# Will this change to a Trainium2 kernel pass its check?

The kernel runs 3 model parts in a row (gemma1b, dsv2, olmo1) on the 8 cores of one Trainium2 chip. It is written with Tile and Bass and kept as a source tree under src/, which a build step joins into one file. The check builds it, runs it in the instruction-level simulator with the race detector on, and compares the outputs with a reference. The source before the change passes.

## The change

~~~diff
--- a/src/common/ffn.py
+++ b/src/common/ffn.py
@@ -1,23 +1,35 @@
 from src.common.consts import ALU
-def lift(nc, s, banks, tiles, depth, gate, up, moving, act_fn, act, hidden, columns, tick=None):
+def lift(nc, s, banks, tiles, depth, gate, up, moving, act_fn, act, hidden, columns, split=0, tick=None):
     pe, sc, dve = s.pe, s.act, s.dve
-    ring, counts = len(banks), []
+    ring, counts, fulls = 3 if split else len(banks), [], {}
+    def products(bank, at, w, m, ks):
+        for k in ks:
+            last = nc.tensor.matmul(bank[: w(m, k).shape[-1], at : at + columns], w(m, k), moving(k), start=k == 0, stop=k == depth - 1)
+        return last
+    if split:
+        for ks in (range(split), range(split, depth)):
+            for i, (m, _) in enumerate(tiles[:ring]):
+                products(banks[2 * i], 0, gate, m, ks)
+                last = products(banks[2 * i + 1], 0, up, m, ks)
+                if ks[-1] == depth - 1:
+                    fulls[i] = pe.up(last)
+                elif i == 0 and tick:
+                    tick()
     for i, (m, rows) in enumerate(tiles):
-        bank = banks[i % ring]
-        if i >= ring:
-            nc.tensor.wait_ge(dve.sem, counts[i - ring])
-        for at, w in ((0, gate), (256, up)):
-            for k in range(depth):
-                last = nc.tensor.matmul(bank[: w(m, k).shape[-1], at : at + columns], w(m, k), moving(k), start=k == 0, stop=k == depth - 1)
-                if tick and i + at + k == 0:
-                    tick()
-        full = pe.up(last)
-        nc.scalar.wait_ge(pe.sem, full)
+        wide = split and i < ring
+        bank, second = (banks[2 * i], banks[2 * i + 1]) if wide else (banks[i % ring],) * 2
+        at = 0 if wide else 256
+        if not wide:
+            if i >= ring:
+                nc.tensor.wait_ge(dve.sem, counts[i - ring])
+            products(bank, 0, gate, m, range(depth))
+            fulls[i] = pe.up(products(bank, 256, up, m, range(depth)))
+        nc.scalar.wait_ge(pe.sem, fulls[i])
         if i >= ring:
             nc.scalar.wait_ge(dve.sem, counts[i - ring])
         lit = sc.up(nc.scalar.activation(act(i % ring)[:rows, :columns], bank[:rows, :columns], act_fn))
         nc.vector.wait_ge(sc.sem, lit)
-        counts.append(dve.up(nc.vector.tensor_tensor(hidden(m), act(i % ring)[:rows, :columns], bank[:rows, 256 : 256 + columns], ALU.mult)))
+        counts.append(dve.up(nc.vector.tensor_tensor(hidden(m), act(i % ring)[:rows, :columns], second[:rows, at : at + columns], ALU.mult)))
     return counts
 def lower(nc, s, banks, outs, depth, down, hidden, ready, out, columns, view):
     pe, sc, dve = s.pe, s.act, s.dve
--- a/src/common/setup.py
+++ b/src/common/setup.py
@@ -7,6 +7,7 @@
 AT = WEIGHT + 138496
 TEMPS = {
     "grow": (AT, [128, 128], BF16),
+    "grow0": (AT + 11520, [128, 128], BF16),
     "key1": (AT + 256, [128, 8, 48], I32),
     "late": (AT + 8448, [128, 2, 384], F32),
     "own": (AT + 3328, [128, 2, 128], BF16),
@@ -24,10 +25,10 @@
     return t
 def load_first(nc, ins, c, t):
     nc.scalar.dma_start(c.ident32[:], t.tables[:, 0:128])
-    nc.scalar.preload_act_table_set(LOG_EXP)
     for name, (first, rows, _, _) in GAINS.items():
         if first < LATER:
-            nc.scalar.dma_start(t.grow[first : first + rows, :], ins[name].rearrange("(r d) -> r d", d=128))
+            dst = t.grow[first - 9 : first - 9 + rows, :] if first else t.grow0[:9, :]
+            nc.scalar.dma_start(dst, ins[name].rearrange("(r d) -> r d", d=128))
 def load_own(nc, ins, c, t, pid):
     for i, name in enumerate(("cos", "sin")):
         mine = ins["gemma1b_" + name].rearrange("(j c) d -> c j d", c=8)[bass.ds(pid, 1), :, :]
@@ -54,12 +55,19 @@
     for at, count, added, factor in [*GAINS.values(), (92, 2, 0.0, 1.0)]:
         if first <= at < last:
             dve.up(nc.vector.tensor_scalar(c.gain[:, at : at + count], got[:, at - first : at - first + count], added, factor, ALU.add, ALU.mult))
+def fill_norm(nc, lanes, arena, c, t):
+    bank = arena.banks[1]
+    with lanes.section("setup.norm", [c.ident, c.gain, t.grow0, bank]) as s:
+        rows = s.pe.up(nc.tensor.transpose(half(bank)[:, 0:9], t.grow0[:9, :], c.ident[:9, :9]))
+        nc.vector.wait_ge(s.pe.sem, rows)
+        gains(nc, s.dve, c, half(bank), 0, 9)
 def fill_first(nc, lanes, arena, c, t):
     b = arena.banks
     uses = [c.ident, c.gain, c.cos1, c.sin1, c.cosq, c.sinq, t.grow, t.own, t.query, b[0], b[2]]
     with lanes.section("setup", uses) as s:
         pe, act, dve = s.pe, s.act, s.dve
-        rows = pe.up(nc.tensor.transpose(half(b[0])[:, 0:LATER], t.grow[:LATER, :], c.ident[:LATER, :LATER]))
+        count = LATER - 9
+        rows = pe.up(nc.tensor.transpose(half(b[0])[:, 0:count], t.grow[:count, :], c.ident[:count, :count]))
         for i in range(2):
             last = nc.tensor.transpose(half(b[2])[:, 64 * i : 64 * i + 48], t.own[:48, i, :], c.ident[:48, :48])
             for k in range(2):
@@ -72,7 +80,7 @@
         nc.scalar.copy(c.cosq[:], half(b[2])[:, 128:320])
         act.up(nc.scalar.copy(c.sinq[:], half(b[2])[:, 320:512]))
         nc.vector.wait_ge(pe.sem, rows)
-        gains(nc, dve, c, half(b[0]), 0, LATER)
+        gains(nc, dve, c, half(b[0]), 9, LATER)
 def mask(nc, lanes, c, t):
     with lanes.section("setup.mask", [c.mask1, c.pos, t.key1, t.late]) as s:
         dve = s.dve
--- a/src/dsv2/attn_out.py
+++ b/src/dsv2/attn_out.py
@@ -1,9 +1,9 @@
 from src.common import ffn, norms
 from src.common.consts import ALU, SILU, gain
-from src.dsv2.config import GEMMA_TILES as G, OWN, TILES
+from src.dsv2.config import GEMMA_TILES as G, OWN, SPLIT, TILES
 def run(env, m):
     nc, lanes, c, b = env.nc, env.lanes, env.c, env.banks
-    uses = [m.sums, m.x1, m.sq, m.xg, m.rs, m.h, c.y0t, c.ident, c.ones, c.gain, c.eps, b[6], b[7]]
+    uses = [m.sums, m.x1, m.sq, m.xg, m.rs, m.h0, m.h1, c.y0t, c.ident, c.ones, c.gain, c.eps, b[6], b[7]]
     with lanes.section("dsv2.attn_out", uses) as s:
         pe, act, dve = s.pe, s.act, s.dve
         full = ffn.fold(nc, pe, c.ident, b[7], lambda r: m.sums[:, r, :, :], TILES * OWN, env.stream.tick)
@@ -22,5 +22,7 @@
         nc.scalar.preload_act_table_set(SILU)
         nc.vector.wait_ge(act.sem, root)
         nc.vector.wait_ge(dve.sem, xg)
-        dve.up(nc.vector.tensor_tensor(m.h[:], m.xg[:], norms.over_tiles(m.rs[:], TILES), ALU.mult))
+        for i, out in enumerate((m.h0, m.h1)):
+            mine = m.xg[:, SPLIT * i : SPLIT * i + SPLIT, :]
+            s.free(dve, dve.up(nc.vector.tensor_tensor(out[:], mine, norms.over_tiles(m.rs[:], SPLIT), ALU.mult)), out)
 
--- a/src/dsv2/config.py
+++ b/src/dsv2/config.py
@@ -1,4 +1,5 @@
 WIDTH, TILES, OWN = 2048, 16, 32
+SPLIT = 8
 GEMMA_TILES = 9
 HEADS, NOPE, ROPE = 2, 128, 64
 LATENT_TILES = 4
--- a/src/dsv2/entry.py
+++ b/src/dsv2/entry.py
@@ -1,9 +1,9 @@
 from src.common import norms
 from src.common.consts import ALU, gain
-from src.dsv2.config import GEMMA_TILES as G, OWN, TILES
+from src.dsv2.config import GEMMA_TILES as G, OWN, SPLIT, TILES
 def run(env, m):
     nc, lanes, c, b = env.nc, env.lanes, env.c, env.banks
-    with lanes.section("dsv2.entry", [c.y0t, m.sq, m.xg, m.rs, m.h, c.ones, c.gain, c.eps, b[7]]) as s:
+    with lanes.section("dsv2.entry", [c.y0t, m.sq, m.xg, m.rs, m.h0, m.h1, c.ones, c.gain, c.eps, b[7]]) as s:
         pe, act, dve = s.pe, s.act, s.dve
         g = gain(c, "dsv2_g_a")
         x = c.y0t[:, :, :OWN]
@@ -15,5 +15,7 @@
         root = norms.root(nc, s, m.rs[:], b[7][:, :OWN], c.eps[:, 2:3], (pe, total))
         nc.vector.wait_ge(act.sem, root)
         nc.vector.wait_ge(dve.sem, xg)
-        dve.up(nc.vector.tensor_tensor(m.h[:], m.xg[:], norms.over_tiles(m.rs[:], TILES), ALU.mult))
+        for i, out in enumerate((m.h0, m.h1)):
+            mine = m.xg[:, SPLIT * i : SPLIT * i + SPLIT, :]
+            s.free(dve, dve.up(nc.vector.tensor_tensor(out[:], mine, norms.over_tiles(m.rs[:], SPLIT), ALU.mult)), out)
 
--- a/src/dsv2/ffn.py
+++ b/src/dsv2/ffn.py
@@ -1,42 +1,47 @@
 from src.common import ffn
 from src.common.consts import ACT, LOG_EXP
-from src.dsv2.config import FIRST, HIDDEN_ROWS, OWN, TILES
+from src.dsv2.config import FIRST, HIDDEN_ROWS, OWN, SPLIT, TILES
 TILES_ROWS = list(enumerate(HIDDEN_ROWS))
 def prepare(env, m):
     for t in (m.gate, m.up):
         env.nc.gpsimd.memset(t[:, 16 * 684 :], 0.0)
 def prepare_lower(env, m):
     env.nc.gpsimd.memset(m.down[:, 5, :], 0.0)
-def _lift(nc, s, m, banks, tiles, hid, a, z, tick=None):
+def _lift(nc, s, m, banks, tiles, hid, a, z, split=0, tick=None):
     return ffn.lift(
         nc, s, banks, tiles, TILES,
         lambda i, k: m.gate[:, 684 * k + 128 * i : 684 * k + 128 * i + 128],
         lambda i, k: m.up[:, 684 * k + 128 * i : 684 * k + 128 * i + 128],
-        lambda k: m.hall2[:, :, k, a:z],
-        ACT.Silu, lambda i: m.act[:, i, :], lambda i: hid[: HIDDEN_ROWS[i], i, :], 8 * (z - a), tick,
+        lambda k: (m.hall20, m.hall21)[k // SPLIT][:, :, k % SPLIT, a:z],
+        ACT.Silu, lambda i: m.act[:, i, :], lambda i: hid[: HIDDEN_ROWS[i], i, :], 8 * (z - a), split, tick,
     )
-def _lower(nc, s, m, banks, outs, hid, part, ready, columns):
+def _lower(nc, s, m, banks, outs, hid, out, ready, columns):
     ffn.lower(
         nc, s, banks, outs, 6,
         lambda n, k: m.down[:, k, 128 * n : 128 * n + 128],
         lambda k: hid[:, k, :], ready,
-        lambda n: part[:, :, n, :], columns, lambda bank: bank.rearrange("p (c t) -> p c t", c=8),
+        out, columns, lambda bank: bank.rearrange("p (c t) -> p c t", c=8),
     )
-def first(env, m):
+def lift(env, m):
     nc, b = env.nc, env.banks
-    with env.lanes.section("dsv2.ffn", [m.hall2, m.gate, m.up, m.down, m.act, m.hida, m.hidb, m.parta, *b[:7]]) as s:
+    with env.lanes.section("dsv2.lift", [m.hall20, m.hall21, m.gate, m.up, m.act, m.hida, m.hidb, *b[:6]]) as s:
         nc.vector.memset(m.hida[:, 5, :], 0.0)
         clear = s.dve.up(nc.vector.memset(m.hidb[:, 5, :], 0.0))
         nc.vector.wait_ge(s.dve.sem, clear)
-        ready = _lift(nc, s, m, b[0:3], TILES_ROWS, m.hida, 0, FIRST, env.stream.tick)
+        _lift(nc, s, m, b[0:6], TILES_ROWS, m.hida, 0, FIRST, SPLIT, env.stream.tick)
         nc.scalar.preload_act_table_set(LOG_EXP)
-        _lower(nc, s, m, b[3:7], range(TILES), m.hida, m.parta, ready, 8 * FIRST)
+def lower(env, m):
+    nc, b = env.nc, env.banks
+    with env.lanes.section("dsv2.lower", [m.hida, m.down, m.parta, *b[3:7]]) as s:
+        _lower(nc, s, m, b[3:7], range(TILES), m.hida, lambda n: m.parta[:, :, n, :], (), 8 * FIRST)
 def lift_piece(env, m, first, last):
     nc, b = env.nc, env.banks
-    with env.lanes.section("dsv2.lift", [m.hall2, m.gate, m.up, m.act, m.hidb, *b[5 : 5 + min(3, last - first)]]) as s:
+    with env.lanes.section("dsv2.lift", [m.hall20, m.hall21, m.gate, m.up, m.act, m.hidb, *b[5 : 5 + min(3, last - first)]]) as s:
         _lift(nc, s, m, b[5:8], TILES_ROWS[first:last], m.hidb, FIRST, OWN)
 def lower_piece(env, m, first, last):
     nc, b = env.nc, env.banks
-    with env.lanes.section("dsv2.lower", [m.hidb, m.down, m.partb, *b[5 : 5 + min(3, last - first)]]) as s:
-        _lower(nc, s, m, b[5:8], range(first, last), m.hidb, m.partb, (), 8 * (OWN - FIRST))
+    half = first // SPLIT
+    part = (m.partb0, m.partb1)[half]
+    with env.lanes.section("dsv2.lower", [m.hidb, m.down, part, *b[5 : 5 + min(3, last - first)]]) as s:
+        _lower(nc, s, m, b[5:8], range(first, last), m.hidb, lambda n: part[:, :, n - SPLIT * half, :], (), 8 * (OWN - FIRST))
 
--- a/src/dsv2/fold.py
+++ b/src/dsv2/fold.py
@@ -1,14 +1,17 @@
 from src.common import ffn
 from src.common.consts import ALU
-from src.dsv2.config import FIRST, OWN, TILES
-def run(env, m, second):
-    nc, lanes, c, b = env.nc, env.lanes, env.c, env.banks
-    a, z = (FIRST, OWN) if second else (0, FIRST)
-    t = z - a
-    sums = m.sumsb if second else m.sumsa
-    with lanes.section("dsv2.fold", [sums, m.x1, m.y1t, c.ident, b[7]]) as s:
-        full = ffn.fold(nc, s.pe, c.ident, b[7], lambda r: sums[:, r, :, :], TILES * t, None if second else env.stream.tick)
-        y = b[7][:, : TILES * t].rearrange("p (n t) -> p n t", n=TILES)
+from src.dsv2.config import FIRST, OWN, SPLIT, TILES
+def _run(env, m, name, sums, tiles, a, z, bank, tick=None):
+    nc, c = env.nc, env.c
+    t, n = z - a, tiles.stop - tiles.start
+    with env.lanes.section(name, [sums, m.x1, m.y1t, c.ident, bank]) as s:
+        full = ffn.fold(nc, s.pe, c.ident, bank, lambda r: sums[:, r, :, :], n * t, tick)
+        y = bank[:, : n * t].rearrange("p (n t) -> p n t", n=n)
         nc.vector.wait_ge(s.pe.sem, full)
-        s.dve.up(nc.vector.tensor_tensor(m.y1t[:, :, a:z], y, m.x1[:, :, a:z], ALU.add))
+        s.dve.up(nc.vector.tensor_tensor(m.y1t[:, tiles, a:z], y, m.x1[:, tiles, a:z], ALU.add))
+def first(env, m):
+    _run(env, m, "dsv2.fold", m.sumsa, slice(0, TILES), 0, FIRST, env.banks[7], env.stream.tick)
+def second(env, m, half):
+    tiles = slice(SPLIT * half, SPLIT * half + SPLIT)
+    _run(env, m, "dsv2.fold", (m.sumsb0, m.sumsb1)[half], tiles, FIRST, OWN, env.banks[half])
 
--- a/src/dsv2/latent.py
+++ b/src/dsv2/latent.py
@@ -1,15 +1,15 @@
 from src.common import norms
 from src.common.consts import ALU, gain
-from src.dsv2.config import LATENT_TILES as L, OWN, TILES
+from src.dsv2.config import LATENT_TILES as L, OWN, SPLIT, TILES
 def run(env, m):
     nc, lanes, c, b = env.nc, env.lanes, env.c, env.banks
-    uses = [m.h, m.wkv, m.wkr, m.lat, m.latg, m.lsq, m.lrs, c.ones, c.gain, c.eps, b[5], b[6]]
+    uses = [m.h0, m.h1, m.wkv, m.wkr, m.lat, m.latg, m.lsq, m.lrs, c.ones, c.gain, c.eps, b[5], b[6]]
     with lanes.section("dsv2.latent", uses) as s:
         pe, act, dve = s.pe, s.act, s.dve
         for n in range(L + 1):
             for k in range(TILES):
                 w = m.wkv[:, k, 128 * n : 128 * n + 128] if n < L else m.wkr[:, k, :]
-                last = nc.tensor.matmul(b[5][:, OWN * n : OWN * n + OWN], w, m.h[:, k, :], start=k == 0, stop=k == TILES - 1)
+                last = nc.tensor.matmul(b[5][:, OWN * n : OWN * n + OWN], w, (m.h0, m.h1)[k // SPLIT][:, k % SPLIT, :], start=k == 0, stop=k == TILES - 1)
         down = pe.up(last)
         y = b[5][:, : L * OWN].rearrange("p (n t) -> p n t", n=L)
         nc.scalar.wait_ge(pe.sem, down)
--- a/src/dsv2/output.py
+++ b/src/dsv2/output.py
@@ -1,12 +1,15 @@
 from src.common import leave
 from src.common.arena import BF16
-from src.dsv2.config import OWN, TILES, WIDTH
-def rows(env, m):
-    c, b = env.c, env.banks
-    with env.lanes.section("dsv2.rows", [m.y1t, c.ident, m.nat, b[4], b[5]]) as s:
-        leave.rows(env.nc, s, b[4:6], c.ident, lambda k: m.y1t[:, k, :], OWN, TILES, m.nat)
-def buffer(env):
-    return env.nc.dram_tensor("y1_all", [8, OWN, WIDTH], BF16)
+from src.dsv2.config import OWN, SPLIT
+HALF = 128 * SPLIT
+def rows(env, m, half):
+    c, bank, nat = env.c, env.banks[2 + half], (m.nat0, m.nat1)[half]
+    with env.lanes.section("dsv2.rows", [m.y1t, c.ident, nat, bank]) as s:
+        leave.rows(env.nc, s, [bank], c.ident, lambda k: m.y1t[:, SPLIT * half + k, :], OWN, SPLIT, nat)
+def buffers(env):
+    return [env.nc.dram_tensor(f"y1_all{half}", [8, OWN, HALF], BF16) for half in range(2)]
 def store(env, every, out):
-    env.nc.sync.dma_start(out.rearrange("(j c) d -> c j d", c=8), every[:, :, :])
+    rows = out.rearrange("(j c) (s d) -> s c j d", c=8, s=2)
+    for half in range(2):
+        env.nc.sync.dma_start(rows[half], every[half][:, :, :])
 
--- a/src/dsv2/plan.py
+++ b/src/dsv2/plan.py
@@ -9,11 +9,13 @@
     "up": (W, [128, 11040], BF16),
     "down": (W + 22080, [128, 6, 2048], BF16),
     "wkr": (A + 25152, [128, 16, 128], BF16),
-    "hall": (W + 138496, [128, 8, 16, 32], BF16),
+    "hall0": (W + 138496, [128, 8, 8, 32], BF16),
+    "hall1": (W + 142592, [128, 8, 8, 32], BF16),
     "xg": (A + 13280, [128, 16, 32], F32),
     "sq": (A + 15328, [128, 16, 32], BF16),
     "lv": (A + 13280, [128, 4, 256], BF16),
-    "h": (A + 16352, [128, 16, 32], BF16),
+    "h0": (A + 16352, [128, 8, 32], BF16),
+    "h1": (A + 16864, [128, 8, 32], BF16),
     "rs": (A + 17376, [128, 32], F32),
     "lat": (A + 17504, [128, 5, 32], BF16),
     "latg": (A + 17824, [128, 4, 32], F32),
@@ -34,15 +36,19 @@
     "part": (A + 37088, [128, 8, 16, 32], BF16),
     "sums": (A + 22848, [128, 8, 16, 32], BF16),
     "x1": (A + 32480, [128, 16, 32], F32),
-    "hall2": (A + 3328, [128, 8, 16, 32], BF16),
+    "hall20": (A + 3328, [128, 8, 8, 32], BF16),
+    "hall21": (A + 7424, [128, 8, 8, 32], BF16),
     "act": (A + 34560, [128, 3, 208], F32),
     "hida": (A + 19744, [128, 6, 48], BF16),
     "hidb": (A, [128, 6, 208], BF16),
     "parta": (A + 23232, [128, 8, 16, 6], BF16),
     "sumsa": (A + 24768, [128, 8, 16, 6], BF16),
-    "partb": (A + 37920, [128, 8, 16, 26], BF16),
-    "sumsb": (A + 44576, [128, 8, 16, 26], BF16),
+    "partb0": (A + 37920, [128, 8, 8, 26], BF16),
+    "partb1": (A + 41248, [128, 8, 8, 26], BF16),
+    "sumsb0": (A + 44576, [128, 8, 8, 26], BF16),
+    "sumsb1": (A + 47904, [128, 8, 8, 26], BF16),
     "y1t": (A + 51232, [128, 16, 32], BF16),
-    "nat": (A + 37088, [128, 2048], BF16),
+    "nat0": (A + 23232, [128, 1024], BF16),
+    "nat1": (A + 20736, [128, 1024], BF16),
 }
 
--- a/src/dsv2/queries.py
+++ b/src/dsv2/queries.py
@@ -1,17 +1,20 @@
 from src.common.consts import ACT, ALU
-from src.dsv2.config import SCALE, TILES
+from src.dsv2.config import SCALE, SPLIT, TILES
 def run(env, m):
     nc, lanes, c, b = env.nc, env.lanes, env.c, env.banks
-    with lanes.section("dsv2.queries", [m.hall, m.wq, m.wqr, m.q, m.t, c.turn32, c.cos2, c.sin2, *b[:4]]) as s:
+    with lanes.section("dsv2.queries", [m.hall0, m.hall1, m.wq, m.wqr, m.q, m.t, c.turn32, c.cos2, c.sin2, *b[:4]]) as s:
         pe, act, dve = s.pe, s.act, s.dve
         full = {}
-        for n in (2, 0, 1):
-            for k in range(TILES):
-                w = m.wqr[:, k, :] if n == 2 else m.wq[:, k, 192 * n : 192 * n + 128]
-                last = nc.tensor.matmul(b[n][:, :256], w, m.hall[:, :, k, :], start=k == 0, stop=k == TILES - 1)
-                if n == 2 and k == 0:
+        for i, hall in enumerate((m.hall0, m.hall1)):
+            for n in (2, 0, 1):
+                for j in range(SPLIT):
+                    k = SPLIT * i + j
+                    w = m.wqr[:, k, :] if n == 2 else m.wq[:, k, 192 * n : 192 * n + 128]
+                    last = nc.tensor.matmul(b[n][:, :256], w, hall[:, :, j, :], start=k == 0, stop=k == TILES - 1)
+                if i:
+                    full[n] = pe.up(last)
+                elif n == 2:
                     env.stream.tick()
-            full[n] = pe.up(last)
         for n in (2, 0, 1):
             nc.scalar.wait_ge(pe.sem, full[n])
             got = act.up(nc.scalar.activation(m.q[:, n, :], b[n][:, :256], ACT.Copy, scale=SCALE))
--- a/src/gemma1b/attn_out.py
+++ b/src/gemma1b/attn_out.py
@@ -1,9 +1,9 @@
 from src.common.consts import ALU, GELU, gain
 from src.common import norms
-from src.gemma1b.config import HEADS, OWN, TILES, TURN
+from src.gemma1b.config import HEADS, OWN, SPLIT, TILES, TURN
 def run(env, m):
     nc, lanes, c, b = env.nc, env.lanes, env.c, env.banks
-    uses = [m.ysums, c.ident, m.sq, m.xg, m.rs, m.t, m.xt, m.x1, m.h2, c.ones, c.gain, c.eps, b[6], b[7], b[5]]
+    uses = [m.ysums, c.ident, m.sq, m.xg, m.rs, m.t, m.xt, m.x1, m.h20, m.h21, c.ones, c.gain, c.eps, b[6], b[7], b[5]]
     with lanes.section("gemma.attn_out", uses) as s:
         pe, act, dve = s.pe, s.act, s.dve
         for i in range(2):
@@ -38,5 +38,7 @@
         nc.scalar.preload_act_table_set(GELU)
         nc.vector.wait_ge(act.sem, root)
         nc.vector.wait_ge(dve.sem, xg)
-        dve.up(nc.vector.tensor_tensor(m.h2[:], m.xg[:], norms.over_tiles(m.rs[:], TILES), ALU.mult))
+        for a, z in ((0, SPLIT), (SPLIT, TILES)):
+            out = m.h21 if a else m.h20
+            s.free(dve, dve.up(nc.vector.tensor_tensor(out[:], m.xg[:, a:z, :], norms.over_tiles(m.rs[:], z - a), ALU.mult)), out)
 
--- a/src/gemma1b/config.py
+++ b/src/gemma1b/config.py
@@ -1,6 +1,7 @@
 TOKENS, WIDTH, TILES = 384, 1152, 9
 HEADS, HEAD = 4, 256
 OWN = 48
+SPLIT = 5
 FIRST = 32
 HIDDEN = 864
 HIDDEN_TILES = [(m * 128, min(128, HIDDEN - m * 128)) for m in range(7)]
--- a/src/gemma1b/ffn.py
+++ b/src/gemma1b/ffn.py
@@ -1,16 +1,16 @@
 from src.common import ffn
 from src.common.consts import ACT, GELU, LOG_EXP
-from src.gemma1b.config import FIRST, HIDDEN_TILES, OWN, TILES
+from src.gemma1b.config import FIRST, HIDDEN_TILES, OWN, SPLIT, TILES
 TILES_ROWS = [(i, rows) for i, (_, rows) in enumerate(HIDDEN_TILES)]
 AT = [at for at, _ in HIDDEN_TILES]
 ROWS = [rows for _, rows in HIDDEN_TILES]
-def _lift(nc, s, m, banks, tiles, hid, a, z, tick=None):
+def _lift(nc, s, m, banks, tiles, hid, a, z, split=0, tick=None):
     return ffn.lift(
         nc, s, banks, tiles, TILES,
         lambda i, k: m.gate[:, k, AT[i] : AT[i] + ROWS[i]],
         lambda i, k: m.up[:, k, AT[i] : AT[i] + ROWS[i]],
-        lambda k: m.hall[:, :, k, a:z],
-        ACT.Gelu_apprx_tanh, lambda i: m.act[:, i, :], lambda i: hid[: ROWS[i], i, :], 8 * (z - a), tick,
+        lambda k: m.hall0[:, :, k, a:z] if k < SPLIT else m.hall1[:, :, k - SPLIT, a:z],
+        ACT.Gelu_apprx_tanh, lambda i: m.act[:, i, :], lambda i: hid[: ROWS[i], i, :], 8 * (z - a), split, tick,
     )
 def _lower(nc, s, m, banks, outs, hid, part, ready, columns):
     ffn.lower(
@@ -21,8 +21,8 @@
     )
 def lift(env, m):
     nc, lanes, b = env.nc, env.lanes, env.banks
-    with lanes.section("gemma.lift", [m.hall, m.gate, m.up, m.act, m.hida, *b[:3]]) as s:
-        _lift(nc, s, m, b[0:3], TILES_ROWS, m.hida, 0, FIRST, env.stream.tick)
+    with lanes.section("gemma.lift", [m.hall0, m.hall1, m.gate, m.up, m.act, m.hida, *b[:6]]) as s:
+        _lift(nc, s, m, b[0:6], TILES_ROWS, m.hida, 0, FIRST, SPLIT, env.stream.tick)
         nc.scalar.preload_act_table_set(LOG_EXP)
 def lower(env, m):
     nc, lanes, b = env.nc, env.lanes, env.banks
@@ -30,7 +30,7 @@
         _lower(nc, s, m, b[3:7], range(TILES), m.hida, m.parta, (), 8 * FIRST)
 def lift_piece(env, m, first, last):
     nc, lanes, b = env.nc, env.lanes, env.banks
-    with lanes.section("gemma.lift", [m.hall, m.gate, m.up, m.act, m.hidb, *b[: min(3, last - first)]]) as s:
+    with lanes.section("gemma.lift", [m.hall0, m.hall1, m.gate, m.up, m.act, m.hidb, *b[: min(3, last - first)]]) as s:
         _lift(nc, s, m, b[0:3], TILES_ROWS[first:last], m.hidb, FIRST, OWN)
 def lower_piece(env, m, first, last):
     nc, lanes, b = env.nc, env.lanes, env.banks
--- a/src/gemma1b/plan.py
+++ b/src/gemma1b/plan.py
@@ -34,9 +34,11 @@
     "yhead": (A + 15168, [128, 8, 9, 24], BF16),
     "ysums": (A + 49792, [128, 8, 9, 24], BF16),
     "t": (A + 30208, [128, 9, 48], F32),
-    "h2": (A + 31936, [128, 9, 48], BF16),
+    "h20": (A + 31936, [128, 5, 48], BF16),
+    "h21": (A + 32416, [128, 4, 48], BF16),
     "x1": (A + 45280, [128, 9, 48], F32),
-    "hall": (A + 32800, [128, 8, 9, 48], BF16),
+    "hall0": (A + 32800, [128, 8, 5, 48], BF16),
+    "hall1": (A + 36640, [128, 8, 4, 48], BF16),
     "act": (A, [128, 3, 256], F32),
     "hida": (A + 3072, [128, 7, 256], BF16),
     "hidb": (A + 52096, [128, 7, 128], BF16),
--- a/src/schedule.py
+++ b/src/schedule.py
@@ -45,10 +45,11 @@
         gemma_ffn(env, g, d)
         dsv2_attention(env, d, g, o)
         dsv2_out(env, d, g, o)
-        d_ffn.first(env, d)
+        d_ffn.lift(env, d)
         env.stream.gate()
         more = o_layer.loads(env, o)
-        env.stream.batch(*more["qkv"][1:])
+        env.stream.batch(*more["qkv"])
+        d_ffn.lower(env, d)
         tail(env, g, d, o, outs, more)
 def gemma_attention(env, g, d, t):
     nc, tc, stream = env.nc, env.tc, env.stream
@@ -58,11 +59,13 @@
     setup.load_own(nc, env.ins, env.c, t, pid)
     *first, wo = g_layer.attention_loads(env, g)
     stream.run(first)
-    with Round(tc, [g.hq[:], g.kvall[:], g.ysums[:], g.hall[:]]) as r:
+    nc.scalar.preload_act_table_set(LOG_EXP)
+    with Round(tc, [g.hq[:], g.kvall[:], g.ysums[:], g.hall0[:], g.hall1[:]]) as r:
         g_entry.root(env, g)
-        setup.fill_first(nc, env.lanes, env.arena, env.c, t)
+        setup.fill_norm(nc, env.lanes, env.arena, env.c, t)
         g_entry.run(env, g)
         r.scatter(0, g.hmine[:])
+        setup.fill_first(nc, env.lanes, env.arena, env.c, t)
         g_keys.run(env, g)
         r.gather(1, g.kvo[:])
         setup.load_rest(nc, env.ins, env.c, t)
@@ -78,7 +81,8 @@
         stream.gate()
         more = d_layer.attention_loads(env, d)
         stream.batch(*more["w_o"], *more["w_lift"])
-        r.gather(3, g.h2[:])
+        r.gather(3, g.h20[:])
+        r.gather(4, g.h21[:])
         setup.fill_rest(nc, env.lanes, env.arena, env.c, t)
 def gemma_ffn(env, g, d):
     stream = env.stream
@@ -94,7 +98,7 @@
 def dsv2_attention(env, d, g, o):
     nc, tc, stream = env.nc, env.tc, env.stream
     more = d_layer.lift_loads(env, d)
-    with Round(tc, [g.sumsa[:], d.hall[:], d.latall[:]]) as r:
+    with Round(tc, [g.sumsa[:], d.hall0[:], d.hall1[:], d.latall[:]]) as r:
         r.scatter(0, g.parta[:])
         d_layer.pack(env, d)
         nc.scalar.preload_act_table_set(GELU)
@@ -104,9 +108,10 @@
         stream.gate()
         stream.batch(*more[2:4])
         d_entry.run(env, d)
-        r.gather(1, d.h[:])
+        r.gather(1, d.h0[:])
+        r.gather(2, d.h1[:])
         d_latent.run(env, d)
-        r.gather(2, d.lat[:])
+        r.gather(3, d.lat[:])
         nc.scalar.preload_act_table_set(GELU)
         g_ffn.lift_piece(env, g, 3, 7)
         nc.scalar.preload_act_table_set(LOG_EXP)
@@ -115,58 +120,65 @@
         stream.batch(*more[4:])
         d_ffn.prepare_lower(env, d)
         stream.batch(*d_layer.lower_loads(env, d))
-        stream.batch(*o_layer.loads(env, o)["k0"])
-        stream.batch(*o_layer.loads(env, o)["k1"])
         d_keys.run(env, d)
     d_scores.run(env, d)
     d_mix.run(env, d)
 def dsv2_out(env, d, g, o):
-    with Round(env.tc, [d.sums[:], d.hall2[:], g.sumsb[:]]) as r:
+    more = o_layer.loads(env, o)
+    with Round(env.tc, [d.sums[:], d.hall20[:], d.hall21[:], g.sumsb[:]]) as r:
         r.scatter(0, d.part[:])
         g_ffn.lower_piece(env, g, 0, 9)
-        r.scatter(2, g.partb[:])
-        o_cache.run(env, o, 0, 16)
+        r.scatter(3, g.partb[:])
         d_attn_out.run(env, d)
         env.stream.gate()
-        env.stream.batch(*o_layer.loads(env, o)["qkv"][:1])
-        r.gather(1, d.h[:])
-        o_cache.run(env, o, 16, 56)
+        env.stream.batch(*more["k0"])
+        r.gather(1, d.h0[:])
+        r.gather(2, d.h1[:])
+        env.stream.batch(*more["k1"])
+        o_cache.run(env, o, 0, 40)
         g_fold.run(env, g, second=True)
 def tail(env, g, d, o, outs, more):
     nc, tc, stream = env.nc, env.tc, env.stream
-    y0, y1, y2 = g_output.buffer(env), d_output.buffer(env), o_output.buffer(env)
-    with Round(tc, [d.sumsa[:], o.hall[:], o.mixall[:], d.sumsb[:], o.res[:], y0[:], y1[:], y2[:]]) as r:
+    y0, y1, y2 = g_output.buffer(env), d_output.buffers(env), o_output.buffer(env)
+    into = [d.sumsa[:], o.hall[:], o.mixall[:], d.sumsb0[:], d.sumsb1[:], o.res[:], y0[:], y1[0][:], y1[1][:], y2[:]]
+    with Round(tc, into) as r:
         r.scatter(0, d.parta[:])
         nc.scalar.preload_act_table_set(SILU)
         d_ffn.lift_piece(env, d, 0, 2)
         nc.scalar.preload_act_table_set(LOG_EXP)
-        d_fold.run(env, d, second=False)
+        d_fold.first(env, d)
         stream.gate()
         stream.batch(*more["v"])
         stream.batch(*more["wo"])
         o_entry.run(env, o, d.y1t)
         r.gather(1, o.h[:])
-        r.scatter(4, d.y1t[:, :, 0:6].rearrange("p (s n) t -> p s n t", s=8))
+        r.scatter(5, d.y1t[:, :, 0:6].rearrange("p (s n) t -> p s n t", s=8))
         g_output.rows(env, g)
-        r.to_rank0(5, g.nat[:48, :])
+        r.to_rank0(6, g.nat[:48, :])
         on_rank0(tc, lambda: g_output.store(env, y0, outs[0]))
         nc.scalar.preload_act_table_set(SILU)
         d_ffn.lift_piece(env, d, 2, 6)
         nc.scalar.preload_act_table_set(LOG_EXP)
         o_token.run(env, o)
-        o_cache.run(env, o, 56, 96)
         o_output.residual(env, o)
-        d_ffn.lower_piece(env, d, 0, 16)
-        r.scatter(3, d.partb[:])
+        o_cache.run(env, o, 40, 96)
+        d_ffn.lower_piece(env, d, 0, 8)
+        r.scatter(3, d.partb0[:])
         o_scores.products(env, o)
         o_scores.weights(env, o)
+        d_ffn.lower_piece(env, d, 8, 12)
         o_scores.flip(env, o)
         o_mix.run(env, o)
         r.gather(2, o.mix[:])
-        d_fold.run(env, d, second=True)
-        d_output.rows(env, d)
-        r.to_rank0(6, d.nat[:32, :])
+        d_ffn.lower_piece(env, d, 12, 16)
+        r.scatter(4, d.partb1[:])
+        d_fold.second(env, d, 0)
+        d_output.rows(env, d, 0)
+        r.to_rank0(7, d.nat0[:32, :])
         o_output.project(env, o)
-        r.to_rank0(7, o.y[:48, :])
-        on_rank0(tc, lambda: (d_output.store(env, y1, outs[1]), o_output.store(env, y2, outs[2])))
+        r.to_rank0(9, o.y[:48, :])
+        d_fold.second(env, d, 1)
+        d_output.rows(env, d, 1)
+        r.to_rank0(8, d.nat1[:32, :])
+        on_rank0(tc, lambda: (o_output.store(env, y2, outs[2]), d_output.store(env, y1, outs[1])))
 
~~~

## Review

The diff calls s.free(dve, ..., out) in src/dsv2/entry.py and src/dsv2/attn_out.py, after which h0 is gathered while h1 may still be written. Where are free, section, Round, scatter, gather, to_rank0 and on_rank0 defined in src/, and which lines call free?

~~~text
$ grep -rnE 'def (free|section|scatter|gather|to_rank0|on_rank0|tick|gate|batch|run)\b|class |\.free\(' src
src/olmo1/mix.py:3:def run(env, m):
src/olmo1/cache.py:3:def run(env, m, first=0, last=PAIRS, banks=(6, 7)):
src/olmo1/token.py:3:def run(env, m):
src/olmo1/entry.py:4:def run(env, m, x):
src/gemma1b/mix.py:4:def run(env, m):
src/gemma1b/queries.py:4:def run(env, m):
src/gemma1b/fold.py:4:def run(env, m, second):
src/gemma1b/scores.py:5:def run(env, m):
src/gemma1b/attn_out.py:4:def run(env, m):
src/gemma1b/entry.py:28:def run(env, m):
src/gemma1b/keys.py:4:def run(env, m):
src/schedule.py:36:def run(tc, ins, outs, stack):
src/common/arena.py:5:class Arena:
src/common/stream.py:1:class Stream:
src/common/stream.py:7:    def tick(self):
src/common/stream.py:10:    def gate(self):
src/common/stream.py:12:    def batch(self, *loads):
src/common/stream.py:22:    def run(self, batches):
src/common/order.py:2:class Line:
src/common/order.py:9:class Section:
src/common/order.py:19:    def free(self, line, count, *tensors):
src/common/order.py:29:class Lanes:
src/common/order.py:34:    def section(self, name, uses):
src/common/env.py:5:class Env:
src/common/exchange.py:4:class Round:
src/common/exchange.py:16:    def gather(self, i, mine, pattern="R p n t -> S p R n t"):
src/common/exchange.py:18:    def scatter(self, i, mine, pattern="R p S n t -> S p R n t"):
src/common/exchange.py:20:    def to_rank0(self, i, mine):
src/common/exchange.py:36:def on_rank0(tc, body):
src/dsv2/latent.py:4:def run(env, m):
src/dsv2/mix.py:4:def run(env, m):
src/dsv2/queries.py:3:def run(env, m):
src/dsv2/fold.py:4:def run(env, m, second):
src/dsv2/scores.py:3:def run(env, m):
src/dsv2/attn_out.py:4:def run(env, m):
src/dsv2/entry.py:4:def run(env, m):
src/dsv2/keys.py:3:def run(env, m):
src/build.py:43:class Module:
src/build.py:112:            self.edit(n.lineno, line.index(n.name.encode(), line.index(b"class " if isinstance(n, ast.ClassDef) else b"def ", n.col_offset) + 4), n.name, self.prefix + n.name)
~~~

The grep placed Section.free at src/common/order.py line 19, Lanes.section at line 34, and Round at src/common/exchange.py line 4. Those lines did not show their bodies. How do free and section hand a tile to the next section or to a gather, and what releases a tile at a section's end?

~~~text
$ cat -n src/common/order.py | sed -n '1,70p'
1	ENGINES = ("pe", "act", "dve", "pool")
2	class Line:
3	    def __init__(self, sem):
4	        self.sem, self.n = sem, 0
5	    def up(self, ins):
6	        ins.then_inc(self.sem, 1)
7	        self.n += 1
8	        return self.n
9	class Section:
10	    def __init__(self, tc, name, sems, uses):
11	        self.tc, self.name, self.uses, self.done = tc, name, list(uses), {}
12	        self.lines = {e: Line(sems[e]) for e in ENGINES}
13	        self.early = set()
14	    def __enter__(self):
15	        self.pe, self.act, self.dve, self.pool = (self.lines[e] for e in ENGINES)
16	        self.ctx = self.tc.tile_critical(name=self.name, done=self.done)
17	        self.ctx.__enter__()
18	        return self
19	    def free(self, line, count, *tensors):
20	        self.done.setdefault((line.sem, count), []).extend(t[:] for t in tensors)
21	        self.early |= {id(t) for t in tensors}
22	    def __exit__(self, *exc):
23	        if exc[0] is None:
24	            last = [t[:] for t in self.uses if id(t) not in self.early]
25	            for line in self.lines.values():
26	                if line.n:
27	                    self.done.setdefault((line.sem, line.n), []).extend(last)
28	        return self.ctx.__exit__(*exc)
29	class Lanes:
30	    RING = 4
31	    def __init__(self, tc):
32	        self.tc, self.turn = tc, 0
33	        self.sets = [{e: tc.alloc_semaphore(f"lane_{e}{i}") for e in ENGINES} for i in range(self.RING)]
34	    def section(self, name, uses):
35	        sems = self.sets[self.turn % self.RING]
36	        self.turn += 1
37	        return Section(self.tc, name, sems, uses)
~~~

The grep named gather, scatter and to_rank0 at src/common/exchange.py lines 16 to 20. The diff gives these calls new round indices, with to_rank0(9) ahead of to_rank0(8) in the tail. What do the indices select, and are there limits or an order on them?

~~~text
$ cat -n src/common/exchange.py | sed -n '1,50p'
1	from concourse import mybir
2	from concourse.libnrt import get_dma_mask_from_physical, logical_to_physical_core_id, PhysicalAddress
3	CHIP = [list(range(8))]
4	class Round:
5	    def __init__(self, tc, into):
6	        self.tc, self.into = tc, into
7	    def __enter__(self):
8	        self.ctx = self.tc.collective(replica_groups=CHIP, shared_outs=self.into, sems=len(self.into))
9	        self.cc = self.ctx.__enter__()
10	        return self
11	    def __exit__(self, *exc):
12	        return self.ctx.__exit__(*exc)
13	    def _send(self, i, mine, **how):
14	        count = self.cc.remote_dma_broadcast_einops(self.into[i], mine, remote_sem=self.cc.sems[i], **how)
15	        self.cc.wait_inc(self.cc.sems[i], count, acquire=[self.into[i]])
16	    def gather(self, i, mine, pattern="R p n t -> S p R n t"):
17	        self._send(i, mine, repeat=pattern)
18	    def scatter(self, i, mine, pattern="R p S n t -> S p R n t"):
19	        self._send(i, mine, rearrange=pattern)
20	    def to_rank0(self, i, mine):
21	        tc, cc, every = self.tc, self.cc, self.into[i]
22	        tc.nc.sync.dma_start(every[0], mine)
23	        for arm in tc.SwitchCoreId(engines=[mybir.EngineType.Pool], n=128):
24	            rank = arm.logical % 8
25	            if rank:
26	                pid, rid, mask = _route(arm, 0)
27	                cc.remote_dma(every[rank], mine, remote_sem=cc.sems[i], pid=pid, routing_id=rid, dma_engine_mask=mask)
28	            else:
29	                phys = [logical_to_physical_core_id(arm.logical + r, arm.node_id_4) for r in range(8)]
30	                total = sum(get_dma_mask_from_physical(p, phys[0]).bit_count() for p in phys[1:])
31	                cc.wait_inc(cc.sems[i], total, acquire=[every])
32	def _route(arm, rank):
33	    phys = logical_to_physical_core_id(arm.logical - arm.logical % 8 + rank, arm.node_id_4)
34	    to = PhysicalAddress.from_phys(phys, node_id=arm.node_id_4)
35	    return to.pnc, to.rid, get_dma_mask_from_physical(int(arm) % 128, phys)
36	def on_rank0(tc, body):
37	    for arm in tc.SwitchCoreId(engines=[mybir.EngineType.SP], n=128):
38	        if arm.logical % 8 == 0:
39	            body()
~~~

Section.free moves a tile to one (semaphore, count) key, and exchange.py lines 14 and 15 pair index i of into with semaphore i. No index order showed. Hazards named: tiles placed in src/dsv2/plan.py, grow0, lift banks, the ring of four lanes, later stream loads. Which tiles does src/dsv2/plan.py, a file of the diff, set beside nat0, nat1, hall20 and sumsb0?

~~~text
$ cat -n src/dsv2/plan.py | sed -n '1,60p'
1	from src.common.arena import BF16, F32, WEIGHT as W, WORK as A
2	TABLE = {
3	    "wkv": (W + 69312, [128, 16, 576], BF16),
4	    "wq": (W + 87744, [128, 16, 384], BF16),
5	    "wqr": (W + 100032, [128, 16, 128], BF16),
6	    "lift": (W + 104128, [128, 4, 512], BF16),
7	    "wo": (W + 108224, [128, 2, 2048], BF16),
8	    "gate": (W + 116416, [128, 11040], BF16),
9	    "up": (W, [128, 11040], BF16),
10	    "down": (W + 22080, [128, 6, 2048], BF16),
11	    "wkr": (A + 25152, [128, 16, 128], BF16),
12	    "hall": (W + 138496, [128, 8, 16, 32], BF16),
13	    "xg": (A + 13280, [128, 16, 32], F32),
14	    "sq": (A + 15328, [128, 16, 32], BF16),
15	    "lv": (A + 13280, [128, 4, 256], BF16),
16	    "h": (A + 16352, [128, 16, 32], BF16),
17	    "rs": (A + 17376, [128, 32], F32),
18	    "lat": (A + 17504, [128, 5, 32], BF16),
19	    "latg": (A + 17824, [128, 4, 32], F32),
20	    "lsq": (A + 18336, [128, 4, 32], BF16),
21	    "lrs": (A + 18592, [128, 32], F32),
22	    "mix": (A + 18720, [128, 2, 256], BF16),
23	    "latall": (A + 29920, [128, 8, 5, 32], BF16),
24	    "q": (A + 32480, [128, 3, 256], BF16),
25	    "kn": (A + 34016, [128, 2, 256], BF16),
26	    "kr": (A + 35040, [128, 2, 256], BF16),
27	    "v": (A + 36064, [128, 2, 256], BF16),
28	    "t": (A + 47008, [128, 2, 256], F32),
29	    "sm": (W + 146688, [128, 4, 256], F32),
30	    "st": (A + 53888, [128, 16], F32),
31	    "p": (W + 138496, [128, 4, 256], BF16),
32	    "inv": (W + 140544, [128, 2, 256], F32),
33	    "pt": (W + 144640, [128, 2, 2, 256], BF16),
34	    "part": (A + 37088, [128, 8, 16, 32], BF16),
35	    "sums": (A + 22848, [128, 8, 16, 32], BF16),
36	    "x1": (A + 32480, [128, 16, 32], F32),
37	    "hall2": (A + 3328, [128, 8, 16, 32], BF16),
38	    "act": (A + 34560, [128, 3, 208], F32),
39	    "hida": (A + 19744, [128, 6, 48], BF16),
40	    "hidb": (A, [128, 6, 208], BF16),
41	    "parta": (A + 23232, [128, 8, 16, 6], BF16),
42	    "sumsa": (A + 24768, [128, 8, 16, 6], BF16),
43	    "partb": (A + 37920, [128, 8, 16, 26], BF16),
44	    "sumsb": (A + 44576, [128, 8, 16, 26], BF16),
45	    "y1t": (A + 51232, [128, 16, 32], BF16),
46	    "nat": (A + 37088, [128, 2048], BF16),
47	}
~~~

The table gave parta A+23232 to 24768 and sumsa A+24768 to 26304, of which nat0 (A+23232 to 25280) covers the first whole and the second in part; hida is A+19744 to 20320, below nat1 at A+20736. The setup hunk adds grow0 at AT+11520. What do setup's TEMPS, LATER, GAINS and load_rest, beside that hunk, place and fill?

~~~text
$ cat -n src/common/setup.py | sed -n '1,80p'
1	import numpy as np
2	from concourse import bass, mybir
3	from src.common.arena import BF16, F32, WEIGHT, half
4	from src.common.consts import ALU, FAR, GAINS, LATER, LOG_EXP, ROWS
5	from src.common import tables
6	I32 = mybir.dt.int32
7	AT = WEIGHT + 138496
8	TEMPS = {
9	    "grow": (AT, [128, 128], BF16),
10	    "key1": (AT + 256, [128, 8, 48], I32),
11	    "late": (AT + 8448, [128, 2, 384], F32),
12	    "own": (AT + 3328, [128, 2, 128], BF16),
13	    "query": (AT + 7424, [128, 2, 2, 128], BF16),
14	    "turns": (AT + 3840, [128, 256], F32),
15	    "grow2": (AT + 4864, [128, 128], BF16),
16	    "key2": (AT + 5120, [128, 8, 32], I32),
17	    "cs2": (AT + 6144, [128, 2, 2, 32], BF16),
18	    "cs2r": (AT + 6400, [128, 2, 2, 4, 32], BF16),
19	}
20	def place(nc, arena):
21	    t = arena.lay("setup", TEMPS)
22	    t.tables = nc.inline_tensor(np.concatenate([tables.identity(), tables.quarter_turn(32), tables.quarter_turn(64)], axis=1), "tables32")
23	    t.where = nc.inline_tensor(tables.positions(), "positions32")
24	    return t
25	def load_first(nc, ins, c, t):
26	    nc.scalar.dma_start(c.ident32[:], t.tables[:, 0:128])
27	    nc.scalar.preload_act_table_set(LOG_EXP)
28	    for name, (first, rows, _, _) in GAINS.items():
29	        if first < LATER:
30	            nc.scalar.dma_start(t.grow[first : first + rows, :], ins[name].rearrange("(r d) -> r d", d=128))
31	def load_own(nc, ins, c, t, pid):
32	    for i, name in enumerate(("cos", "sin")):
33	        mine = ins["gemma1b_" + name].rearrange("(j c) d -> c j d", c=8)[bass.ds(pid, 1), :, :]
34	        nc.sync.dma_start(t.own[:48, i, :], mine.rearrange("o j d -> (o j) d"))
35	        tiles = ins["gemma1b_" + name].rearrange("(s k p) d -> s p k d", s=2, p=96)
36	        nc.sync.dma_start(t.query[:96, i, :, :], tiles[bass.ds(pid % 2, 1), :, :, :].rearrange("o p k d -> (o p) k d"))
37	    nc.sync.dma_start(c.pos[:, 2:6], t.where[:, bass.ds(pid * 4 + 2, 4)])
38	def load_rest(nc, ins, c, t):
39	    nc.gpsimd.iota(t.key1[:], [[1, 8], [8, 48]], base=0, channel_multiplier=0)
40	    nc.gpsimd.dma_start(t.turns[:], t.tables[:, 128:384])
41	    nc.gpsimd.dma_start(c.pos[:, 0:2], t.where[:, 0:2])
42	    for name, (first, rows, _, _) in GAINS.items():
43	        if first >= LATER:
44	            at = first - LATER
45	            nc.gpsimd.dma_start(t.grow2[at : at + rows, :], ins[name].rearrange("(r d) -> r d", d=128))
46	    for row, name in ((92, "olmo1_cos"), (93, "olmo1_sin")):
47	        for at in (0, 64):
48	            nc.gpsimd.dma_start(t.grow2[row - LATER : row - LATER + 1, at : at + 64], ins[name][:, :])
49	    for i, name in enumerate(("cos", "sin")):
50	        tiles = ins["dsv2_" + name].rearrange("(j q c) d -> c j q d", q=2, c=4)
51	        for k in range(4):
52	            nc.gpsimd.dma_start(t.cs2[32 * k : 32 * k + 32, i, :, :], tiles[k, :, :, :])
53	def gains(nc, dve, c, got, first, last):
54	    for at, count, added, factor in [*GAINS.values(), (92, 2, 0.0, 1.0)]:
55	        if first <= at < last:
56	            dve.up(nc.vector.tensor_scalar(c.gain[:, at : at + count], got[:, at - first : at - first + count], added, factor, ALU.add, ALU.mult))
57	def fill_first(nc, lanes, arena, c, t):
58	    b = arena.banks
59	    uses = [c.ident, c.gain, c.cos1, c.sin1, c.cosq, c.sinq, t.grow, t.own, t.query, b[0], b[2]]
60	    with lanes.section("setup", uses) as s:
61	        pe, act, dve = s.pe, s.act, s.dve
62	        rows = pe.up(nc.tensor.transpose(half(b[0])[:, 0:LATER], t.grow[:LATER, :], c.ident[:LATER, :LATER]))
63	        for i in range(2):
64	            last = nc.tensor.transpose(half(b[2])[:, 64 * i : 64 * i + 48], t.own[:48, i, :], c.ident[:48, :48])
65	            for k in range(2):
66	                at = 128 + 192 * i + 96 * k
67	                last = nc.tensor.transpose(half(b[2])[:, at : at + 96], t.query[:96, i, k, :], c.ident[:96, :96])
68	        own = pe.up(last)
69	        nc.scalar.wait_ge(pe.sem, own)
70	        nc.scalar.copy(c.cos1[:], half(b[2])[:, 0:48])
71	        nc.scalar.copy(c.sin1[:], half(b[2])[:, 64:112])
72	        nc.scalar.copy(c.cosq[:], half(b[2])[:, 128:320])
73	        act.up(nc.scalar.copy(c.sinq[:], half(b[2])[:, 320:512]))
74	        nc.vector.wait_ge(pe.sem, rows)
75	        gains(nc, dve, c, half(b[0]), 0, LATER)
76	def mask(nc, lanes, c, t):
77	    with lanes.section("setup.mask", [c.mask1, c.pos, t.key1, t.late]) as s:
78	        dve = s.dve
79	        key = t.key1[:].rearrange("p c j -> p (c j)")
80	        for g in range(2):
~~~

setup.py showed late ending at AT+11520 (8448 plus 2*384*4), so grow0 meets no other TEMPS tile; AT is WEIGHT+138496. Named hazards still open: other plans at those bytes, and olmo loads moved after d_ffn.lift while down and gate live. Which plan entries in src/olmo1 sit on W or A offsets?

~~~text
$ grep -rnE '^    "[a-z0-9_]+": \(\(?[WA] ?\+|^    "[a-z0-9_]+": \([WA],|GAINS|^LATER|^WEIGHT|^WORK|^    "(gemma|dsv2|olmo)[a-z0-9_]*": \(|^PAIRS|^W |^A ' src/olmo1
src/olmo1/config.py:3:PAIRS = HEADS * SEQS
src/olmo1/plan.py:3:    "k": (W + 71232, [128, 96, 128], BF16),
src/olmo1/plan.py:4:    "v": (W + 46656, [128, 96, 128], BF16),
src/olmo1/plan.py:5:    "wq": (W + 95808, [128, 16, 256], BF16),
src/olmo1/plan.py:6:    "wk": (W + 104000, [128, 16, 256], BF16),
src/olmo1/plan.py:7:    "wv": (W + 138496, [128, 16, 256], BF16),
src/olmo1/plan.py:8:    "wo0": (W + 112192, [128, 8, 256], BF16),
src/olmo1/plan.py:9:    "wo1": (W + 146688, [128, 8, 256], BF16),
src/olmo1/plan.py:10:    "mean": (A + 11520, [128, 6], F32),
src/olmo1/plan.py:11:    "cen": (A + 11552, [128, 16, 6], F32),
src/olmo1/plan.py:12:    "cg": (A + 11936, [128, 16, 6], F32),
src/olmo1/plan.py:13:    "sq": (A + 12320, [128, 16, 6], BF16),
src/olmo1/plan.py:14:    "rs": (A + 12512, [128, 8], F32),
src/olmo1/plan.py:15:    "h": (A + 12544, [128, 16, 6], BF16),
src/olmo1/plan.py:16:    "hall": (A + 13280, [128, 8, 16, 6], BF16),
src/olmo1/plan.py:17:    "qk": (A + 14816, [128, 192], BF16),
src/olmo1/plan.py:18:    "turned": (A + 15200, [128, 192], F32),
src/olmo1/plan.py:19:    "qr": (A + 15968, [128, 192], BF16),
src/olmo1/plan.py:20:    "vt": (A + 16352, [128, 96], F32),
src/olmo1/plan.py:21:    "prod": (A + 16736, [128, 96], F32),
src/olmo1/plan.py:22:    "s": (A + 17120, [128, 96], F32),
src/olmo1/plan.py:23:    "st": (A + 17504, [128, 16], F32),
src/olmo1/plan.py:24:    "p": (A + 17568, [128, 128], BF16),
src/olmo1/plan.py:25:    "inv": (A + 17824, [128, 96], F32),
src/olmo1/plan.py:26:    "pt": (A + 18336, [128, 96], BF16),
src/olmo1/plan.py:27:    "new": (A + 18528, [128, 128], F32),
src/olmo1/plan.py:28:    "t": (A + 19040, [128, 96], F32),
src/olmo1/plan.py:29:    "mix": (A + 19424, [128, 2, 48], BF16),
src/olmo1/plan.py:30:    "mixall": (A + 52256, [128, 8, 2, 48], BF16),
src/olmo1/plan.py:31:    "res": (A + 30400, [128, 8, 2, 6], BF16),
src/olmo1/plan.py:32:    "resp": (A + 30592, [128, 2, 48], BF16),
src/olmo1/plan.py:33:    "x": (A + 30784, [128, 256], BF16),
src/olmo1/plan.py:34:    "y": (A + 31296, [128, 256], BF16),
~~~

That grep showed olmo1 qkv at W+95808 to 112192 and W+138496 to 146688, clear of gate (W+116416 to 138496), up (W to 22080) and down (W+22080 to 46656); its olmo tiles leave A+20736 to 22784 empty. GAINS and sizes lie outside src/olmo1. Which tiles does src/gemma1b/plan.py, a file of the diff, set near W+150016, A+20736 and A+23232?

~~~text
$ cat -n src/gemma1b/plan.py | sed -n '1,60p'
1	from src.common.arena import BF16, F32, WEIGHT as W, WORK as A
2	TABLE = {
3	    "wk": (W, [128, 9, 256], BF16),
4	    "wv": (W + 4608, [128, 9, 256], BF16),
5	    "wq": (W + 9216, [128, 9, 256], BF16),
6	    "wo": (W + 13824, [128, 2, 1152], BF16),
7	    "gate": (W + 22080, [128, 9, 864], BF16),
8	    "up": (W + 37632, [128, 9, 864], BF16),
9	    "down": (W + 53184, [128, 7, 1152], BF16),
10	    "xo": (A, [128, 1152], BF16),
11	    "xt": (A + 2304, [128, 9, 48], F32),
12	    "sq": (A + 4032, [128, 9, 48], BF16),
13	    "xg": (A + 4896, [128, 9, 48], F32),
14	    "rs": (A + 49600, [128, 48], F32),
15	    "kprod": (A + 6624, [128, 4, 48], F32),
16	    "ksq": (A + 7392, [128, 2, 48], BF16),
17	    "krs": (A + 7584, [128, 48], F32),
18	    "kvo": (A + 7776, [128, 4, 48], BF16),
19	    "kvall": (A + 8160, [128, 8, 4, 48], BF16),
20	    "hmine": (A + 11232, [128, 8, 9, 24], BF16),
21	    "hq": (A + 39712, [128, 8, 9, 24], BF16),
22	    "vt": (A + 47008, [128, 2, 384], BF16),
23	    "v": (A + 43168, [128, 3, 256], BF16),
24	    "qprod": (A + 15168, [128, 4, 192], F32),
25	    "qsq": (A + 18240, [128, 2, 192], BF16),
26	    "qrs": (A + 19008, [128, 192], F32),
27	    "qt": (A + 19776, [128, 2, 192], BF16),
28	    "sm": (A + 20544, [128, 2, 384], F32),
29	    "p": (A + 23616, [128, 2, 384], BF16),
30	    "inv": (A + 25152, [128, 192], F32),
31	    "pt": (A + 28224, [128, 3, 192], BF16),
32	    "st": (A + 29376, [128, 16], F32),
33	    "mix": (A + 29440, [128, 2, 192], BF16),
34	    "yhead": (A + 15168, [128, 8, 9, 24], BF16),
35	    "ysums": (A + 49792, [128, 8, 9, 24], BF16),
36	    "t": (A + 30208, [128, 9, 48], F32),
37	    "h2": (A + 31936, [128, 9, 48], BF16),
38	    "x1": (A + 45280, [128, 9, 48], F32),
39	    "hall": (A + 32800, [128, 8, 9, 48], BF16),
40	    "act": (A, [128, 3, 256], F32),
41	    "hida": (A + 3072, [128, 7, 256], BF16),
42	    "hidb": (A + 52096, [128, 7, 128], BF16),
43	    "parta": (A + 6912, [128, 8, 9, 32], BF16),
44	    "partb": (A, [128, 8, 9, 16], BF16),
45	    "sumsa": (A + 20544, [128, 8, 9, 32], BF16),
46	    "sumsb": (A + 49792, [128, 8, 9, 16], BF16),
47	    "fold": (A + 11520, [128, 9, 32], F32),
48	    "fsq": (A + 12672, [128, 9, 32], BF16),
49	    "nat": (A + 26304, [128, 1152], BF16),
50	}
~~~

The gemma plan tops out at W+69312 in the weight part (down, W+53184 plus 7*1152*2), so grow0 meets no gemma weight; by A+20736 and A+23232 lie gemma sm, p, sumsa, whose sections end before the tail only likely. How do stream.tick, gate and batch work, since the lift and queries hunks move the tick and schedule.py moves batches?

~~~text
$ cat -n src/common/stream.py | sed -n '1,40p'
1	class Stream:
2	    DEPTH = 8
3	    def __init__(self, tc):
4	        self.tc, self.turn = tc, 0
5	        self.sems = [tc.alloc_semaphore(f"stream{i}") for i in range(self.DEPTH)]
6	        self.pace, self.ticks, self.need = tc.alloc_semaphore("pace"), 0, 0
7	    def tick(self):
8	        self.tc.nc.tensor.nop().then_inc(self.pace, 1)
9	        self.ticks += 1
10	    def gate(self):
11	        self.need = self.ticks
12	    def batch(self, *loads):
13	        sem = self.sems[self.turn % self.DEPTH]
14	        tensors = list({id(load[0]): load[0] for load in loads}.values())
15	        with self.tc.tile_critical(name=f"load{self.turn}", done={(sem, 16 * len(loads)): [t[:] for t in tensors]}):
16	            if self.need:
17	                self.tc.nc.sync.wait_ge(self.pace, self.need)
18	                self.need = 0
19	            for tensor, source, *dst in loads:
20	                self.tc.nc.sync.dma_start(dst[0] if dst else tensor[:], source).then_inc(sem, 16)
21	        self.turn += 1
22	    def run(self, batches):
23	        for loads in batches:
24	            self.batch(*loads)
25	def pieces(tensor, source, cuts, dst=None):
26	    dst = tensor[:] if dst is None else dst
27	    edges = [0, *cuts, source.shape[1]]
28	    return [(tensor, source[:, a:z, :], dst[:, a:z, :]) for a, z in zip(edges, edges[1:])]
~~~

tick emits a tensor nop that raises pace, gate records the tick count, and batch makes the sync queue wait for it and passes a done map on a reused semaphore; the diff moves no gate line. What do docs say of tile_critical's done map, semaphores reused by later sections, and limits on the sems and shared_outs of a collective, which the diff widens?

~~~text
$ grep -rnE 'tile_critical|shared_outs|wait_inc' docs
(library or docs, not printed)
~~~

The grep pointed to docs/trainium-docs/programming-models/02-tile.md, lines 118 to 128 on sections without done, line 140 on one with done, and line 87 on other cores' writes; it showed no limit on collective sems. Which rule of that page decides Section.free, that is, when a tile listed under an earlier count is handed on while the section still uses other tiles, and how counts start over?

~~~text
$ cat -n docs/trainium-docs/programming-models/02-tile.md | sed -n '116,176p'
(library or docs, not printed)
~~~

For a section with done, lines 147 to 157 of that page say that listed values are reckoned from its entry, that each body instruction is held back until earlier work on its own tensors is over, that tensors laid by alloc_sbuf_tensor_at over the same bytes, each with its own name, have their accesses ordered against each other except between instructions of one body, and that a listed semaphore goes on counting until the context closes. Section.free then needs at least a true count. src/dsv2/output.py now passes leave.rows a list of one bank. How do rows in src/common/leave.py index banks and reuse them?

~~~text
$ cat -n src/common/leave.py | sed -n '1,40p'
1	from src.common.arena import half
2	def rows(nc, s, banks, ident, src, tokens, tiles, out, first=()):
3	    pe, act, dve = s.pe, s.act, s.dve
4	    for line, count in first:
5	        nc.tensor.wait_ge(line.sem, count)
6	    for g, at in enumerate(range(0, tiles, 8)):
7	        n = min(8, tiles - at)
8	        for k in range(n):
9	            last = nc.tensor.transpose(half(banks[g])[:tokens, 128 * k : 128 * k + 128], src(at + k), ident[:, :])
10	        full = pe.up(last)
11	        dst, got = out[:tokens, 128 * at : 128 * (at + n)], half(banks[g])[:tokens, : 128 * n]
12	        if g % 2:
13	            nc.vector.wait_ge(pe.sem, full)
14	            dve.up(nc.vector.tensor_copy(dst, got))
15	        else:
16	            nc.scalar.wait_ge(pe.sem, full)
17	            act.up(nc.scalar.copy(dst, got))
~~~

leave.rows takes one bank per eight tiles, so eight tiles use banks[0] alone, with ACT waiting for pe. Still open: whether gain columns 0 to 8 are the columns that gemma entry needs between fill_norm and fill_first, and names the diff removed. Which rows do the gain table and LATER hold, who uses gain and cos1, and where do h, h2, hall and nat remain?

~~~text
$ grep -rnE 'gain\(c|c\.gain|^GAINS|^LATER|^WORK|^WEIGHT|^    "[a-z0-9_]+": \([0-9]+, [0-9A-Z]+, |copy\(c\.ident|c\.cos1\[|\bm\.(h2|hall2|nat)\b|\bm\.h\[|\b[dg]\.(h|h2|hall|nat)\b' src
src/olmo1/token.py:5:    uses = [m.hall, m.wq, m.wk, m.wv, m.qk, m.turned, m.qr, m.vt, m.prod, c.turn64, c.gain, c.ones32, *b[:4]]
src/olmo1/token.py:24:        t = dve.up(nc.vector.tensor_scalar(m.turned[:], b[2][:, : 2 * PAIRS], c.gain[:, 93:94], None, ALU.mult))
src/olmo1/token.py:27:        t = dve.up(nc.vector.scalar_tensor_tensor(m.qr[:], b[0][:, : 2 * PAIRS], c.gain[:, 92:93], m.turned[:], ALU.mult, ALU.add))
src/olmo1/entry.py:6:    uses = [x, m.mean, m.cen, m.cg, m.sq, m.rs, m.h, c.ones, c.gain, c.eps, b[6], b[7]]
src/olmo1/entry.py:18:        cg = dve.up(nc.vector.tensor_tensor(m.cg[:], m.cen[:], norms.over_tokens(gain(c, "olmo1_g_a"), OWN), ALU.mult))
src/olmo1/entry.py:24:        dve.up(nc.vector.tensor_tensor(m.h[:], m.cg[:], norms.over_tiles(m.rs[:, :OWN], TILES), ALU.mult))
src/gemma1b/queries.py:6:    uses = [m.hq, m.wq, m.qprod, m.qsq, m.qrs, m.qt, c.ones, c.gain, c.eps, c.cosq, c.sinq, b[5], b[6], b[7]]
src/gemma1b/queries.py:19:        turned = heads.turn(nc, s, view(lo), view(hi), gain(c, "gemma1b_g_qn"), order(c.cosq[:]), order(c.sinq[:]), lambda i: view(m.qprod[:, i, :]), counts)
src/gemma1b/output.py:6:    with env.lanes.section("gemma.rows", [c.y0t, c.ident, m.nat, b[4], b[5]]) as s:
src/gemma1b/output.py:7:        leave.rows(env.nc, s, b[4:6], c.ident, lambda k: c.y0t[:, k, :], OWN, TILES, m.nat)
src/gemma1b/fold.py:9:    uses = [sums, m.fold, m.fsq, m.rs, m.x1, c.y0t, c.ident, c.ones, c.gain, c.eps, b[7], b[6]]
src/gemma1b/fold.py:20:        gained = dve.up(nc.vector.tensor_tensor(yg, y, norms.over_tokens(gain(c, "gemma1b_g_m2"), t), ALU.mult))
src/gemma1b/attn_out.py:6:    uses = [m.ysums, c.ident, m.sq, m.xg, m.rs, m.t, m.xt, m.x1, m.h2, c.ones, c.gain, c.eps, b[6], b[7], b[5]]
src/gemma1b/attn_out.py:23:        gains = gain(c, "gemma1b_g_a2").unsqueeze(2).unsqueeze(3).to_broadcast([128, TILES, 2, TURN])
src/gemma1b/attn_out.py:34:        xg = dve.up(nc.vector.tensor_tensor(m.xg[:], m.x1[:], norms.over_tokens(gain(c, "gemma1b_g_m"), OWN), ALU.mult))
src/gemma1b/attn_out.py:41:        dve.up(nc.vector.tensor_tensor(m.h2[:], m.xg[:], norms.over_tiles(m.rs[:], TILES), ALU.mult))
src/gemma1b/entry.py:15:        ident = dve.up(nc.vector.tensor_copy(c.ident[:], c.ident32[:]))
src/gemma1b/entry.py:30:    with lanes.section("gemma.entry", [m.xt, m.xg, m.rs, m.hmine, c.gain]) as s:
src/gemma1b/entry.py:32:        xg = dve.up(nc.vector.tensor_tensor(m.xg[:], m.xt[:], norms.over_tokens(gain(c, "gemma1b_g_a"), OWN), ALU.mult))
src/gemma1b/keys.py:6:    uses = [m.hmine, m.wk, m.wv, m.kprod, m.ksq, m.krs, m.kvo, c.ones, c.gain, c.eps, c.cos1, c.sin1, *b[:4]]
src/gemma1b/keys.py:21:        turned = heads.turn(nc, s, lo, hi, gain(c, "gemma1b_g_kn"), c.cos1[:], c.sin1[:], prod, counts)
src/schedule.py:61:    with Round(tc, [g.hq[:], g.kvall[:], g.ysums[:], g.hall[:]]) as r:
src/schedule.py:81:        r.gather(3, g.h2[:])
src/schedule.py:97:    with Round(tc, [g.sumsa[:], d.hall[:], d.latall[:]]) as r:
src/schedule.py:107:        r.gather(1, d.h[:])
src/schedule.py:132:        r.gather(1, d.h[:])
src/schedule.py:151:        r.to_rank0(5, g.nat[:48, :])
src/schedule.py:168:        r.to_rank0(6, d.nat[:32, :])
src/common/setup.py:56:            dve.up(nc.vector.tensor_scalar(c.gain[:, at : at + count], got[:, at - first : at - first + count], added, factor, ALU.add, ALU.mult))
src/common/setup.py:59:    uses = [c.ident, c.gain, c.cos1, c.sin1, c.cosq, c.sinq, t.grow, t.own, t.query, b[0], b[2]]
src/common/setup.py:70:        nc.scalar.copy(c.cos1[:], half(b[2])[:, 0:48])
src/common/setup.py:88:    uses = [c.ident, c.ones32, c.turn32, c.turn64, c.gain, c.mask2, c.cos2, c.sin2, c.pos, t.turns, t.grow2, t.key2, t.cs2, t.cs2r, b[1], b[3]]
src/common/consts.py:7:GAINS = {
src/common/consts.py:8:    "gemma1b_g_a": (0, 9, 1.0, D1), "gemma1b_g_a2": (9, 9, 1.0, D1), "gemma1b_g_m": (18, 9, 1.0, D1), "gemma1b_g_m2": (27, 9, 1.0, D1),
src/common/consts.py:9:    "gemma1b_g_kn": (36, 2, 0.0, 16.0), "gemma1b_g_qn": (38, 2, 0.0, 1.0),
src/common/consts.py:10:    "dsv2_g_a": (40, 16, 0.0, D2), "dsv2_g_m": (56, 16, 0.0, D2), "dsv2_g_c": (72, 4, 0.0, math.sqrt(512.0)), "olmo1_g_a": (76, 16, 0.0, D2),
src/common/consts.py:12:LATER = 40
src/common/consts.py:36:def gain(c, name):
src/common/consts.py:38:    return c.gain[:, first : first + rows]
src/dsv2/latent.py:6:    uses = [m.h, m.wkv, m.wkr, m.lat, m.latg, m.lsq, m.lrs, c.ones, c.gain, c.eps, b[5], b[6]]
(53 lines in all)
~~~

The last lines closed the gain hazard: g_a fills columns 0 to 8 and gemma entry line 32 reads those, while cos1 and g_kn serve keys, after fill_first. The 53 matches were cut, so leftover uses of removed names are not excluded. Still open: olmo banks between sections and the o_cache cuts. Does the changed kernel pass the check?

## Verdict

1. The change splits some gathered and scattered tiles in two, splits the first lifts over six banks, fills gain columns 0 to 8 early and moves olmo loads. 2. Placement: hall20, hall21, partb0, partb1, sumsb0 and sumsb1 tile their old ranges. grow0 at AT+11520 starts where late ends. nat1 (A+20736 to 22784) lies above hida's end, A+20320. 3. nat0 (A+23232 to 25280) covers parta and part of sumsa. By line 154 of the Tile page, tensors laid by alloc_sbuf_tensor_at over the same bytes, each with its own name, are ordered against each other outside the body of a section with done and at its edges; exchange.py line 15 acquires sumsa before the first fold, which precedes nat0. Release of parta's send is likely covered, not read. 4. Section.free: DVE writes h0 and h1 at the listed counts, and page lines 147 and 157 count from entry. Each new round index matches its into entry. 5. Lift: tiles 3 to 5 take banks 0 to 2 after counts 0 to 2, which follow the ACT and DVE reads of wide tiles 0 and 1. 6. GAINS from 9 to 38 minus 9 give 31 rows; LATER is 40. Entry reads columns 0 to 8 after fill_norm. 7. olmo qkv misses gate, up and down, and by stream.py lines 7 to 18 the first batch after a gate holds the sync queue until pace reaches the ticks counted at that gate. 8. Open: whether olmo residual, weights or flip keep a result in banks 0 to 3 or 5 to 7 between sections, the cut at 40 in o_cache, collective limits and leftover names. That bank reuse weighs most; it likely holds, so the kernel likely passes.

Forecast: passes.

## The check

~~~text
tile_stack_gemma1b_dsv2_olmo1.py: 49 modules, 1596 lines
Relative error of output 0 in the simulator: 4.996e-03
Relative error of output 1 in the simulator: 6.588e-03
Relative error of output 2 in the simulator: 7.414e-03
1 passed
~~~

## What the pass rests on

The check passed with relative errors 4.996e-03, 6.588e-03 and 7.414e-03, so the bank reuse left open did not fail. The split lift in src/common/ffn.py puts tiles 3 to 5 into banks that wide tiles 0 and 1 hold. What is the exact text of its waits now, and does anything but the tensor wait order those rewrites?

~~~text
$ cat -n src/common/ffn.py | sed -n '1,56p'
1	from src.common.consts import ALU
2	def lift(nc, s, banks, tiles, depth, gate, up, moving, act_fn, act, hidden, columns, split=0, tick=None):
3	    pe, sc, dve = s.pe, s.act, s.dve
4	    ring, counts, fulls = 3 if split else len(banks), [], {}
5	    def products(bank, at, w, m, ks):
6	        for k in ks:
7	            last = nc.tensor.matmul(bank[: w(m, k).shape[-1], at : at + columns], w(m, k), moving(k), start=k == 0, stop=k == depth - 1)
8	        return last
9	    if split:
10	        for ks in (range(split), range(split, depth)):
11	            for i, (m, _) in enumerate(tiles[:ring]):
12	                products(banks[2 * i], 0, gate, m, ks)
13	                last = products(banks[2 * i + 1], 0, up, m, ks)
14	                if ks[-1] == depth - 1:
15	                    fulls[i] = pe.up(last)
16	                elif i == 0 and tick:
17	                    tick()
18	    for i, (m, rows) in enumerate(tiles):
19	        wide = split and i < ring
20	        bank, second = (banks[2 * i], banks[2 * i + 1]) if wide else (banks[i % ring],) * 2
21	        at = 0 if wide else 256
22	        if not wide:
23	            if i >= ring:
24	                nc.tensor.wait_ge(dve.sem, counts[i - ring])
25	            products(bank, 0, gate, m, range(depth))
26	            fulls[i] = pe.up(products(bank, 256, up, m, range(depth)))
27	        nc.scalar.wait_ge(pe.sem, fulls[i])
28	        if i >= ring:
29	            nc.scalar.wait_ge(dve.sem, counts[i - ring])
30	        lit = sc.up(nc.scalar.activation(act(i % ring)[:rows, :columns], bank[:rows, :columns], act_fn))
31	        nc.vector.wait_ge(sc.sem, lit)
32	        counts.append(dve.up(nc.vector.tensor_tensor(hidden(m), act(i % ring)[:rows, :columns], second[:rows, at : at + columns], ALU.mult)))
33	    return counts
34	def lower(nc, s, banks, outs, depth, down, hidden, ready, out, columns, view):
35	    pe, sc, dve = s.pe, s.act, s.dve
36	    ring, freed = len(banks), []
37	    for i, n in enumerate(outs):
38	        bank = banks[i % ring]
39	        if i >= ring:
40	            line, count = freed[i - ring]
41	            nc.tensor.wait_ge(line.sem, count)
42	        for k in range(depth):
43	            if i == 0 and ready:
44	                nc.tensor.wait_ge(dve.sem, ready[k])
45	            last = nc.tensor.matmul(bank[:, :columns], down(n, k), hidden(k), start=k == 0, stop=k == depth - 1)
46	        full = pe.up(last)
47	        if i % 2:
48	            nc.vector.wait_ge(pe.sem, full)
49	            freed.append((dve, dve.up(nc.vector.tensor_copy(out(n), view(bank[:, :columns])))))
50	        else:
51	            nc.scalar.wait_ge(pe.sem, full)
52	            freed.append((sc, sc.up(nc.scalar.copy(out(n), view(bank[:, :columns])))))
53	def fold(nc, pe, ident, bank, parts, columns, tick=None):
54	    for r in range(8):
55	        last = nc.tensor.matmul(bank[:, :columns], ident[:, :], parts(r), start=r == 0, stop=r == 7)
56	        if tick and r == 0:
~~~

The diff makes the split lift lean on the tensor wait on dve.sem before tile 3 enters banks[0]; which engine pair meets there follows from the lift loop. Where in lib/concourse is RaceCondition raised?

~~~text
$ grep -rnE 'RaceCondition|race_detect|happens.before|vector.clock' lib/concourse
(library or docs, not printed)
~~~

Line 24 of src/common/ffn.py is the wait on the tensor queue ahead of a rewrite; lines 27 and 29 hold back ACT and line 31 DVE, neither the PE. The grep pointed to lib/concourse/race_detector.pyi, lines 41 to 54 for exception kinds. What does a PsumBankConflict there mean, against RaceCondition, for a matmul beside an ACT read of one bank?

~~~text
$ cat -n lib/concourse/race_detector.pyi | sed -n '36,100p'
(library or docs, not printed)
~~~

The stub describes two cases of PsumBankConflict: two engines touch the same PSUM bank in the same quadrant of 32 partitions without an order between them, where a read counts as well and the bytes need not overlap; or matmuls from different row tiles of the Tensor Engine write one bank. Line 24 of src/common/ffn.py is the wait that the split lift's bank reuse rests on. Does the check name a race between a matmul and the ACT read of bank 0 if the split lift alone loses that wait?

In the split lift, tile 0 has its gate product in banks[0] and its up product in banks[1], and tile 3 goes back into banks[0] at line 25 of src/common/ffn.py. The tensor queue's wait on counts[0] at line 24 puts the ACT read at line 30 and the DVE product at line 32 before that rewrite. Without it in split lifts, the matmuls of tile 3 run behind those of tile 2 unordered with the ACT read of tile 0, so the race detector should stop the run in the first gemma lift.

~~~diff
--- a/src/common/ffn.py
+++ b/src/common/ffn.py
@@ -21,7 +21,8 @@
         at = 0 if wide else 256
         if not wide:
             if i >= ring:
-                nc.tensor.wait_ge(dve.sem, counts[i - ring])
+                if not split:
+                    nc.tensor.wait_ge(dve.sem, counts[i - ring])
             products(bank, 0, gate, m, range(depth))
             fulls[i] = pe.up(products(bank, 256, up, m, range(depth)))
         nc.scalar.wait_ge(pe.sem, fulls[i])
~~~

Data race: PsumBankConflict or another RaceCondition in the first gemma lift, between a gate matmul of tile 3 into banks[0] and the ACT activation that reads tile 0 there; no outputs are compared.

~~~text
tile_stack_gemma1b_dsv2_olmo1.py: 49 modules, 1597 lines
E   concourse.bass_interp.WorkerRaceCondition: Worker process crashed during simulation: 3 (exit code 1)
E   Worker 3 raised bass_rust.PsumBankConflict: PSUM bank conflict (core 2): PE WRITE(bank0) and the earlier Activation READ(bank0) both use PSUM bank 0, partitions 0-31, and nothing orders them: the earlier instruction is Activation instruction #41 and engine PE is only synchronized with Activation instructions through #40. Two engines may not access one 2048-byte PSUM bank within the same 32-partition quadrant at the same time, reads included and whether or not their bytes overlap (here partitions 0-127 on Activation and 0-127 on PE): the bank is one single-ported RAM per partition and the hardware does not arbitrate. On trn2 the NEFF runs to completion and NRT reports TRAINIUM_NC_ERROR_TYPE_PSUM_COLLISION (NRT_EXEC_COMPLETED_WITH_ERR, code 1004), a colliding read can return corrupted data and a colliding Activation or DVE write is mostly dropped; measured for every pairing of a PE write, an Activation read or write and a DVE read or write in one block, clean across quadrants and across banks. Order the two with a semaphore wait, or put them on different banks. (neuron-cc's schedul
E   Prior Instruction I-804 : ACT Activation wait:S[DMAHOSTGEN3_88]>=16 out=[dt.float32@timed_kernel/gemma_act_151_set:[[768, 128], [1, 256]]] in=[dt.float32@bank0_set:[[512, 128], [1, 256]], 0, 1, 0] func=ActivationFunctionType.Gelu_apprx_tanh  update:S[lane_act3]++1 layer=timed_kernel
E   Current Instruction I-815 :  PE Matmult out=[dt.float32@bank0_set:[[512, 128], [1, 256]]] in=[dt.bfloat16@timed_kernel/gemma_hall0_149_set:[[1920, 128], [240, 8], [1, 32]], dt.bfloat16@timed_kernel/gemma_gate_116_set+384:[[7776, 128], [1, 128]]] start_tensor_calc=True stop_tensor_calc=False tile_size=(128, 128) tile_position=(0, 0)  layer=timed_kernel
E   Prior READ AP: PhysicalAccessPattern(ap=[[512, 128], [1, 256]], offset=0, dtype=dt.float32, dynamic_ap_info=None, memref='bank0', memsetref='bank0_set', shape_register=None, bass_ap=None)
E   Current WRITE AP: PhysicalAccessPattern(ap=[[512, 128], [1, 256]], offset=0, dtype=dt.float32, dynamic_ap_info=None, memref='bank0', memsetref='bank0_set', shape_register=None, bass_ap=None)
E   Prior Instruction Traceback:
E     File "test_sim_stack_gemma1b_dsv2_olmo1.py", line 1161, in test_tile_stack_gemma1b_dsv2_olmo1
E       _rtest()
E     File "test_sim_stack_gemma1b_dsv2_olmo1.py", line 867, in test_tile_stack_gemma1b_dsv2_olmo1
E       _ret = tile_stack_gemma1b_dsv2_olmo1_kernel(tc, ins, outs)
E     File "src/main.py:17, in tile_stack_gemma1b_dsv2_olmo1_kernel
E       schedule__run(tc, {name: ap for name, ap in ins.items()}, outs, stack)
E     File "src/schedule.py:45, in schedule__run
E       schedule__gemma_ffn(env, g, d)
E     File "src/schedule.py:89, in schedule__gemma_ffn
E       gemma1b_ffn__lift(env, g)
E     File "src/gemma1b/ffn.py:25, in gemma1b_ffn__lift
E       gemma1b_ffn___lift(nc, s, m, b[0:6], gemma1b_ffn__TILES_ROWS, m.hida, 0, gemma1b_config__FIRST, gemma1b_config__SPLIT, env.stream.tick)
E     File "src/gemma1b/ffn.py:8, in gemma1b_ffn___lift
E       return common_ffn__lift(
E     File "src/common/ffn.py:31, in common_ffn__lift
E       lit = sc.up(nc.scalar.activation(act(i % ring)[:rows, :columns], bank[:rows, :columns], act_fn))
E   Current Instruction Traceback:
E     File "test_sim_stack_gemma1b_dsv2_olmo1.py", line 1161, in test_tile_stack_gemma1b_dsv2_olmo1
E       _rtest()
E     File "test_sim_stack_gemma1b_dsv2_olmo1.py", line 867, in test_tile_stack_gemma1b_dsv2_olmo1
E       _ret = tile_stack_gemma1b_dsv2_olmo1_kernel(tc, ins, outs)
E     File "src/main.py:17, in tile_stack_gemma1b_dsv2_olmo1_kernel
E       schedule__run(tc, {name: ap for name, ap in ins.items()}, outs, stack)
E     File "src/schedule.py:45, in schedule__run
E       schedule__gemma_ffn(env, g, d)
E     File "src/schedule.py:89, in schedule__gemma_ffn
E       gemma1b_ffn__lift(env, g)
E     File "src/gemma1b/ffn.py:25, in gemma1b_ffn__lift
E       gemma1b_ffn___lift(nc, s, m, b[0:6], gemma1b_ffn__TILES_ROWS, m.hida, 0, gemma1b_config__FIRST, gemma1b_config__SPLIT, env.stream.tick)
E     File "src/gemma1b/ffn.py:8, in gemma1b_ffn___lift
E       return common_ffn__lift(
E     File "src/common/ffn.py:26, in common_ffn__lift
E       products(bank, 0, gate, m, range(depth))
E     File "src/common/ffn.py:7, in products
E       last = nc.tensor.matmul(bank[: w(m, k).shape[-1], at : at + columns], w(m, k), moving(k), start=k == 0, stop=k == depth - 1)
1 failed
~~~

## Why

In src/common/ffn.py, the split lift keeps tile 0 in banks[0] and banks[1], and tile 3 returns to banks[0]. Before that, the tensor queue waits on dve.sem for counts[0]; the DVE product behind that count itself waits for the ACT activation that reads banks[0]. With this wait the check passed; with it removed from split lifts, the run stopped in the first gemma lift with PsumBankConflict between a PE write and an earlier Activation read of bank0. The runs do not isolate the dsv2 lift, the early release in Section.free, the placement of nat0 or the moved olmo loads. In these runs, matmuls returning to a lift bank held where the tensor queue waited on the DVE count of the tile three places earlier, and failed in the split gemma lift without that wait.

Read before the verdict: src/common/order.py:1-70, src/common/exchange.py:1-50, src/dsv2/plan.py:1-60, src/common/setup.py:1-80, src/gemma1b/plan.py:1-60, src/common/stream.py:1-40, docs/trainium-docs/programming-models/02-tile.md:116-176, src/common/leave.py:1-40.
